# Will this change to a Trainium2 kernel pass its check?

The kernel runs 3 model parts in a row (ditxl, bertb, codegen350) on the 8 cores of one Trainium2 chip. It is written with Tile and Bass and kept as a source tree under src/, which a build step joins into one file. The check builds it, runs it in the instruction-level simulator with the race detector on, and compares the outputs with a reference. The source before the change passes.

## The change

~~~diff
--- a/src/ditxl/up.py
+++ b/src/ditxl/up.py
@@ -20,13 +20,14 @@
     t, s, act, n = k.t, k.s, k.act, c.CHUNKS[m]
     act.wait_ge(s.up_pe, 5 * u + m + 1)
     act.activation(t.d_hid[:n, m, :], k.bank(bank)[:n, :384], ACT.Gelu_apprx_tanh, bias=t.d_cols[:n, c.B_UP + m : c.B_UP + m + 1]).then_inc(s.up_act, 1)
-def late(k, m, bank):
+def late(k, m, bank, first=0, last_chunk=c.KC):
     t, s, pe, n = k.t, k.s, k.pe, c.CHUNKS[m]
     if m == 0:
         for p in range(c.PIECES):
             pe.wait_ge(getattr(s, f"x_h2_1{p}"), exchange.RECV)
         k.act.wait_ge(s.dn_pe, 9)
-    for j in range(c.KC):
+    for j in range(first, last_chunk):
         last = pe.matmul(k.bank(bank)[:n, :384], t.d_wup[:, j, 128 * m : 128 * m + n], t.d_h2a1[:, :, j, :], start=j == 0, stop=j == c.KC - 1)
-    last.then_inc(s.up_pe, 1)
+    if last_chunk == c.KC:
+        last.then_inc(s.up_pe, 1)
 
--- a/src/schedule.py
+++ b/src/schedule.py
@@ -60,20 +60,20 @@
     keys.turns(k, 0, (0, 4, 5))
     keys.turned(k, k.pe, 3)
     boproj.project(k)
-    up.late(k, 4, 2)
+    up.late(k, 4, 2, 0, 4)
     boproj.ln_start(k)
+    up.late(k, 4, 2, 4)
+    boproj.ln_end(k)
     k.pe.wait_ge(k.s.up_act, 8)
-    keys.turns(k, 3, (3,))
-    boproj.ln_end(k)
+    warm(k, 3, 3)
+    rot.ranks(k), rot.masks(k)
     k.act.preload_act_table(ACT.Gelu_apprx_tanh)
     up.gelu(k, 1, 3, 1), up.gelu(k, 1, 4, 2)
-    keys.turned(k, k.pe, 4)
     ff.up(k), ff.residual(k)
     k.act.preload_act_table_set("natural_log_exp_and_others")
-    keys.turns(k, 4, (6, 7))
+    keys.turns(k, 3, (6, 7))
     ff.down(k)
-    rot.ranks(k), rot.masks(k)
-    keys.turned(k, k.pe, 6)
+    keys.turned(k, k.pe, 5)
     ff.ln_start(k)
     down.down(k, 1, 0, 2)
     ff.ln_end(k)
@@ -84,13 +84,13 @@
     rot.rotation(k, 5)
     k.pe.wait_ge(k.s.bd_act, 5)
     k.pe.wait_ge(k.s.ro_act, 1)
-    keys.turns(k, 6, (6, 7, 0))
+    keys.turns(k, 5, (6, 7, 0))
     k.pe.wait_ge(k.s.ro_act, 2)
-    keys.turns(k, 9, (4,))
+    keys.turns(k, 8, (4,))
     k.pe.wait_ge(k.s.cr_dve, rot.COLUMNS)
-    keys.turns(k, 10, (5,))
-    keys.turned(k, k.pe, 9)
-    keys.turns(k, 11, (6,))
+    keys.turns(k, 9, (5,))
+    keys.turned(k, k.pe, 7)
+    keys.turns(k, 10, (6, 7))
     keys.turned(k, k.pe, 12)
     down.residual(k, 1)
 def codegen350(k):
--- a/src/stream_order.py
+++ b/src/stream_order.py
@@ -12,13 +12,13 @@
     g.rows(k)
     g.keys(k, 2)
     wait(s.x_mix0, RECV)
-    b.up(k, 0)
+    b.up(k, 0), b.up(k, 1)
     wait(s.at_pv, 2)
     wait(s.x_h2_02, RECV)
-    b.up(k, 1)
+    b.up(k, 2)
     wait(s.x_hand1, RECV)
     wait(s.op_pe, 10)
-    b.up(k, 2), b.up(k, 3), g.keys(k, 3), b.down(k, 0), g.keys(k, 0)
+    b.up(k, 3), g.keys(k, 3), b.down(k, 0), g.keys(k, 0)
     wait(s.x_bmix, RECV)
     b.down(k, 1), b.down(k, 2)
     wait(s.rd_pe, 3)
@@ -27,9 +27,8 @@
     g.qkv(k)
     wait(s.up_pe, 10)
     g.keys(k, 1)
-    wait(s.bu_pe, 3)
+    wait(s.x_hand_c, RECV)
     g.ff(k)
-    wait(s.x_hand_c, RECV)
     wait(s.bd_pe, 2)
     for i in range(4):
         g.values(k, i)
~~~

## Review

The change moves up.late, keys.turns and stream_order waits. What order do the calls in src/schedule.py have before the change?

~~~text
$ cat -n src/schedule.py | sed -n '1,80p'
1	from concourse import mybir
2	from src.bertb import ff, qkv as bqkv
3	from src.bertb import heads as bheads
4	from src.bertb import oproj as boproj
5	from src.bertb import out as bout
6	from src.codegen350 import ff as cff
7	from src.codegen350 import keys, rot, scores
8	from src.codegen350 import qkv as cqkv
9	from src import stream_order as stream
10	from src.codegen350.load import COUNTS
11	from src.plan import FIRST, LOADED, SECOND, SUM
12	from src.common import exchange, setup
13	from src.common.warm import warm
14	from src.ditxl import columns, down, heads, ln1, load, mod, oproj, out, own, qkv, up
15	BF, ACT = mybir.dt.bfloat16, mybir.ActivationFunctionType
16	def first_vectors(k):
17	    mod.silu(k)
18	    load.short_rows(k)
19	    columns.first_biases(k, 6)
20	    mod.first(k, 7)
21	    load.late_rows(k)
22	def start(k):
23	    k.act.preload_act_table_set("exp_and_others")
24	    setup.constants(k)
25	    load.early(k)
26	    qkv.fixed(k)
27	    mod.cond(k, 7)
28	    k.act.preload_act_table_set("natural_log_exp_and_others")
29	    ln1.ln1(k, lambda: first_vectors(k), lambda: mod.first_total(k, 7))
30	    mod.apply_first(k)
31	def ditxl(k):
32	    heads.run(k)
33	    oproj.send_mix(k)
34	    mod.second_total(k, 4)
35	    own.own_rows(k, 4)
36	    bqkv.columns(k, 4)
37	    oproj.project(k, 0), oproj.ln2_start(k, 0), oproj.ln2_end(k, 0), oproj.send_h2(k, 0)
38	    oproj.project(k, 1)
39	    up.up(k, 0)
40	    oproj.ln2_start(k, 1)
41	    up.up(k, 1)
42	    oproj.ln2_end(k, 1), oproj.send_h2(k, 1)
43	    k.act.preload_act_table(ACT.Gelu_apprx_tanh)
44	    up.up(k, 2)
45	    bqkv.fixed(k)
46	    down.residual(k, 0)
47	    down.down(k, 0, 0, 6)
48	    down.down(k, 0, 6, 9)
49	    down.total(k, 0, 0), bqkv.hand_over(k, 0)
50	    down.total(k, 0, 1), bqkv.hand_over(k, 1)
51	    for m in range(3):
52	        up.late(k, m, m + 1), up.gelu(k, 1, m, m + 1)
53	    k.act.preload_act_table_set("natural_log_exp_and_others")
54	def bertb(k):
55	    bqkv.products(k), bqkv.empty(k)
56	    bheads.run(k, lambda: (down.total(k, 0, 2), boproj.residual(k)))
57	    boproj.send_mix(k, 8)
58	    up.late(k, 3, 1)
59	    k.pe.wait_ge(k.s.at_mix, 8)
60	    keys.turns(k, 0, (0, 4, 5))
61	    keys.turned(k, k.pe, 3)
62	    boproj.project(k)
63	    up.late(k, 4, 2)
64	    boproj.ln_start(k)
65	    k.pe.wait_ge(k.s.up_act, 8)
66	    keys.turns(k, 3, (3,))
67	    boproj.ln_end(k)
68	    k.act.preload_act_table(ACT.Gelu_apprx_tanh)
69	    up.gelu(k, 1, 3, 1), up.gelu(k, 1, 4, 2)
70	    keys.turned(k, k.pe, 4)
71	    ff.up(k), ff.residual(k)
72	    k.act.preload_act_table_set("natural_log_exp_and_others")
73	    keys.turns(k, 4, (6, 7))
74	    ff.down(k)
75	    rot.ranks(k), rot.masks(k)
76	    keys.turned(k, k.pe, 6)
77	    ff.ln_start(k)
78	    down.down(k, 1, 0, 2)
79	    ff.ln_end(k)
80	    cqkv.hand_over(k)
~~~

The change moves rot.ranks and rot.masks before ff.up, and schedule.py line 7 imports rot from src/codegen350. What do ranks and masks wait on and which engines do they run on?

~~~text
$ cat -n src/codegen350/rot.py | sed -n '1,44p'
1	from src.common.kernel import ALU
2	from src.codegen350 import config as c
3	def ranks(k):
4	    t, s, dve = k.t, k.s, k.dve
5	    for arm in dve.switch_core_id(n=128):
6	        one = 1.0 if arm.logical % 8 == 0 else 0.0
7	        dve.memset(t.c_first[:], one).then_inc(s.cr_dve, 1)
8	        dve.memset(t.c_fr[:], one).then_inc(s.cr_dve, 1)
9	def masks(k):
10	    t, s, dve = k.t, k.s, k.dve
11	    for out, value in (
12	        (t.c_rot4[:], 0.0), (t.c_row[:, 0, :], 1.0), (t.c_row[:, 1, :], 0.0), (t.c_one[:], 1.0), (t.c_hrow[:, 0, 0:64], 1.0), (t.c_hrow[:, 1, 64:128], 1.0),
13	        (t.c_hrow[:, 0, 64:128], 0.0), (t.c_hrow[:, 1, 0:64], 0.0), (t.c_p[:], 0.0),
14	    ):
15	        dve.memset(out, value).then_inc(s.cr_dve, 1)
16	def rotation(k, bank):
17	    t, s, dve, pe = k.t, k.s, k.dve, k.pe
18	    dve.wait_ge(s.rows_c, 48)
19	    dve.wait_ge(s.cr_dve, 11)
20	    for h in range(2):
21	        for odd in range(2):
22	            at = slice(64 * h + odd, 64 * h + 32, 2)
23	            dve.tensor_copy(t.c_row[:, 0, at], t.c_cs[:, 0, :]).then_inc(s.cr_dve, 1)
24	            dve.tensor_scalar(t.c_row[:, 1, at], t.c_cs[:, 1, :], -1.0 if odd else 1.0, None, ALU.mult).then_inc(s.cr_dve, 1)
25	    pe.wait_ge(s.cr_dve, 19)
26	    ps = k.bank(bank)[:, 0:2]
27	    for i in range(2):
28	        last = pe.matmul(ps[:, i : i + 1], t.c_row[:, i, :], t.c_one[:], start=True, stop=True)
29	    last.then_inc(s.cr_pe, 1)
30	    pairs = t.ident[:].rearrange("p (a two) -> p a two", two=2)
31	    dve.wait_ge(s.cr_pe, 1)
32	    dve.tensor_copy(t.c_csc[:], ps).then_inc(s.cr_dve, 1)
33	    dve.tensor_copy(t.c_swap[:, :, 0], pairs[:, :, 1]).then_inc(s.cr_dve, 1)
34	    dve.tensor_copy(t.c_swap[:, :, 1], pairs[:, :, 0]).then_inc(s.cr_dve, 1)
35	    dve.wait_ge(s.cr_dve, 22)
36	    dve.tensor_scalar(t.c_swap[:], t.c_swap[:], t.c_csc[:, 1:2], None, ALU.mult).then_inc(s.cr_dve, 1)
37	    dve.wait_ge(s.cr_dve, 23)
38	    swapped = t.c_swap[:].rearrange("p a two -> p (a two)")
39	    dve.scalar_tensor_tensor(t.c_rot[:], t.ident[:], t.c_csc[:, 0:1], swapped, ALU.mult, ALU.add).then_inc(s.cr_dve, 1)
40	    dve.wait_ge(s.cr_dve, 24)
41	    for i in range(4):
42	        h, r = i // 2, i % 2
43	        dve.tensor_copy(t.c_rot4[:, i, 64 * r : 64 * r + 64], t.c_rot[:, 64 * h : 64 * h + 64]).then_inc(s.cr_dve, 1)
44	COLUMNS, ROT = 20, 28
~~~

The imports of schedule.py name src/plan.py. How are the memory plans of the three layers put together?

~~~text
$ cat -n src/plan.py | sed -n '1,49p'
1	from concourse import mybir
2	from src.common.arena import BASE, END, run
3	from src.bertb import plan as b
4	from src.codegen350 import plan as c
5	from src.ditxl import plan as d
6	BF, F32 = mybir.dt.bfloat16, mybir.dt.float32
7	f, z = "load", "cout"
8	CONST, at = run(
9	    0,
10	    ("ident", [128, 128], BF, f, z), ("ones", [128, 128], BF, f, z), ("ident_f", [128, 128], F32, f, z), ("eps6", [128, 1], F32, f, z), ("eps5", [128, 1], F32, f, z),
11	)
12	D_COLS, at = d.columns(at)
13	B_COLS, at = b.columns(at)
14	C_CONSTS, EARLY_AT = c.consts(at)
15	EARLY, MIDDLE_AT = d.early(EARLY_AT)
16	D_FF, b_ff_at = d.ff(EARLY_AT)
17	B_FF, k0_at = b.ff(b_ff_at)
18	K0, k0_end = c.key(k0_at, 0, "oproj")
19	B_ROUND0, round0_end = b.over_round0(EARLY_AT)
20	C_RECEIVED, received_end = c.received(round0_end)
21	C_WO, _ = c.wo(EARLY_AT)
22	C_WEIGHTS, weights_end = c.weights(b_ff_at)
23	MIDDLE, ROWS_AT = d.middle(MIDDLE_AT)
24	ff_at = MIDDLE_AT + 20736
25	B_OVER_WO, over_wo_end = b.over_wo(MIDDLE_AT)
26	V012, _ = c.values(MIDDLE_AT, 0, 1, 2)
27	V3, _ = c.values(b_ff_at + 18432, 3)
28	C_VALUES = C_RECEIVED + V012 + V3 + C_WO
29	B_OVER_UP, k1_at = b.over_up(ff_at)
30	K1, k1_end = c.key(k1_at, 1, "bup")
31	ROWS, FIRST_AT = d.rows(ROWS_AT)
32	B_ACTS, acts_end = b.acts(ROWS_AT)
33	B_FIRST, k2_at = b.first(FIRST_AT)
34	C_WQKV, _ = c.wqkv(FIRST_AT)
35	C_ACTS, c_acts_end = c.acts(FIRST_AT + 13824)
36	K2, k3_at = c.key(k2_at, 2, "load")
37	K3, end = c.key(k3_at, 3, "load")
38	PLAN = CONST + D_COLS + B_COLS + C_CONSTS + EARLY + D_FF + B_FF + C_VALUES + C_WEIGHTS + MIDDLE + B_ROUND0 + B_OVER_WO + B_OVER_UP
39	PLAN += C_WQKV + ROWS + B_ACTS + B_FIRST + C_ACTS + K0 + K1 + K2 + K3
40	FREE = END - BASE - end
41	assert received_end <= EARLY_AT + 2 * 6912 and k0_end <= MIDDLE_AT and weights_end <= k0_at and over_wo_end <= ff_at and k1_end <= ff_at + 10368
42	assert c_acts_end <= k2_at and acts_end <= FIRST_AT, (c_acts_end - k2_at, acts_end - FIRST_AT)
43	assert FREE >= 0, FREE
44	LOADED = {"late_v": {"c_v0", "c_v1", "c_v2", "c_v3", "c_wo"}}
45	LATE = LOADED["late_v"]
46	NEW = {"c_nmax", "c_mrow", "c_ps", "c_dd", "c_u", "c_mix", "c_part", "b_out"}
47	SUM = {"c_part", "c_pr", "c_blk", "c_y", "ident"}
48	FIRST = {n for n, *_ in PLAN} - LATE - NEW - SUM | {"ident"}
49	SECOND = NEW | LATE | {"c_sb", "c_nm", "c_p", "c_xm", "c_z", "c_v", "c_hid", "c_wdn", "c_hrow", "c_fr", "c_bdn", "ones", "ident", "b_y"}
~~~

src/plan.py line 3 imports src/bertb/plan.py. Where do the tiles of that layer lie, and until when are they live?

~~~text
$ cat -n src/bertb/plan.py | sed -n '1,34p'
1	from concourse import mybir
2	from src.common.arena import run
3	from src.bertb.config import D, E, FF, HC, KC, L, NT, ROWS, T
4	BF, F32 = mybir.dt.bfloat16, mybir.dt.float32
5	def columns(at):
6	    return run(at, ("b_rows", [ROWS, 128], BF, "load", "qkv"), ("b_cols", [128, ROWS], F32, "qkv", "cout"), ("b_up", [HC, 128], BF, "load", "bup"))
7	UP, DN = [128, KC, 768], [128, 6, D]
8	def first(at):
9	    return run(
10	        at,
11	        ("b_wqkv", [128, 3, KC, 128], BF, "load", "bqkv"), ("b_wo", [128, KC, D], BF, "load", "boproj"), ("b_pT", [128, 2, NT, T], BF, "battn", "battn"),
12	        ("b_wup0", UP, BF, "load", "bup"), ("b_wup1", UP, BF, "load", "bup"),
13	    )
14	def ff(at):
15	    return run(at, ("b_wup2", UP, BF, "oproj", "bup"), ("b_wup3", UP, BF, "oproj", "bup"), ("b_wdn0", DN, BF, "oproj", "bdn"))
16	def over_round0(at):
17	    return run(at, ("b_wdn3", DN, BF, "bqkv", "bdn"))
18	def over_wo(at):
19	    return run(at, ("b_wdn1", DN, BF, "upc", "bdn"), ("b_wdn2", DN, BF, "upc", "bdn"), ("b_out", [L, D], BF, "bout", "bout"))
20	def over_up(at):
21	    return run(at, ("b_hid", [128, HC, L], BF, "bup", "bdn"), ("b_x1b", [128, KC, L], F32, "bup", "bdn"))
22	def acts(at):
23	    ch = [128, KC, L]
24	    return run(
25	        at,
26	        ("b_xa", [128, 8, KC, L], BF, "upc", "bqkv"),
27	        *((f"b_{n}{h}", [128, T], BF, "upc", "battn") for n in ("qT", "kT") for h in range(2)),
28	        ("b_vT", [128, T], BF, "bqkv", "bqkv"), ("b_vA", [128, NT, 2, E + 1], BF, "upc", "battn"),
29	        ("b_nmax", [128, 2 * NT], BF, "battn", "battn"), ("b_rec", [128, NT, 1], F32, "battn", "battn"),
30	        ("b_mix", [128, NT, 128], BF, "battn", "battn"), ("b_mr", [L, 8, 128], BF, "upc", "boproj"), ("b_mT", ch, BF, "boproj", "boproj"),
31	        ("b_xb", ch, F32, "bqkv", "boproj"), ("b_r", ch, F32, "boproj", "bdn"), ("b_rb", ch, BF, "boproj", "bdn"), ("b_c", ch, BF, "boproj", "bdn"),
32	        ("b_sq", ch, BF, "boproj", "bdn"), ("b_rstd", [128, L], F32, "boproj", "bdn"), ("b_t", ch, BF, "boproj", "bdn"),
33	        ("b_x1", ch, BF, "boproj", "bdn"), ("b_y", ch, BF, "bdn", "bout"),
34	    )
~~~

src/plan.py line 4 imports src/codegen350/plan.py. Where do the tiles for feed-forward and rotation lie?

~~~text
$ cat -n src/codegen350/plan.py | sed -n '1,38p'
1	from concourse import mybir
2	from src.common.arena import run
3	from src.codegen350.config import B, D, E, KC, PIECE, XC
4	BF, F32 = mybir.dt.bfloat16, mybir.dt.float32
5	CACHE = [128, PIECE, 128]
6	def consts(at):
7	    f, z = "load", "cout"
8	    return run(
9	        at,
10	        ("c_rot", [128, 128], BF, f, z), ("c_rot4", [128, 4, 128], BF, f, z), ("c_swap", [128, 64, 2], BF, f, z), ("c_row", [1, 2, 128], F32, f, z), ("c_cs", [1, 2, 16], BF, f, z),
11	        ("c_one", [1, 1], F32, f, z), ("c_csc", [128, 2], F32, f, z), ("c_hrow", [1, 2, 128], BF, f, z),
12	        ("c_first", [128, 1], F32, f, z), ("c_fr", [1, B], BF, f, z), ("c_bdn", [1, D], BF, f, z),
13	    )
14	def key(at, i, first):
15	    return run(at, (f"c_k{i}", CACHE, BF, first, "cattn"))
16	def received(at):
17	    return run(at, ("c_ya", [128, 8, XC, 48], BF, "boproj", "cqkv"))
18	def values(at, *pieces):
19	    return run(at, *((f"c_v{i}", CACHE, BF, "bout", "cattn") for i in pieces))
20	def wo(at):
21	    return run(at, ("c_wo", [128, 2, D], BF, "bout", "cout"))
22	def wqkv(at):
23	    return run(at, ("c_wqkv", [128, 3, KC, 128], BF, "bup", "cqkv"))
24	def weights(at):
25	    return run(at, ("c_wup", [128, KC, 512], BF, "bdn", "cattn"), ("c_wdn", [128, 4, D], BF, "bdn", "cout"))
26	def acts(at):
27	    f, x, h = "bdn", [128, XC, B], [128, B]
28	    return run(
29	        at,
30	        ("c_x", x, BF, "bout", "cout"), ("c_c", x, BF, "cqkv", "cqkv"), ("c_sq", x, BF, "cqkv", "cqkv"), ("c_rstd", h, F32, "cqkv", "cqkv"),
31	        ("c_t", x, BF, "cqkv", "cqkv"), ("c_hT", [128, KC, B], BF, "cqkv", "cattn"),
32	        ("c_q", h, BF, "cqkv", "cattn"), ("c_k", h, BF, "cqkv", "cattn"), ("c_v", [64, 2, B], BF, "cqkv", "cattn"), ("c_qbd", [128, 4, B], BF, "cqkv", "cattn"),
33	        ("c_z", [64, 2, B], BF, "cqkv", "cattn"), ("c_sb", [128, 2, B], BF, "cattn", "cattn"), ("c_nm", [B, 2], F32, "cattn", "cattn"),
34	        ("c_nmax", [B, 2], BF, "cattn", "cattn"), ("c_mrow", [1, 2, B], BF, "cattn", "cattn"), ("c_p", [128, 4, B], BF, f, "cattn"),
35	        ("c_ps", [128, 2, B], F32, "cattn", "cattn"), ("c_dd", [128, 2, B], F32, "cattn", "cattn"), ("c_u", [64, 2, B], F32, "cattn", "cattn"), ("c_mix", [128, 2, B], BF, "cattn", "cout"),
36	        ("c_hid", [128, 4, B], BF, "cattn", "cout"), ("c_xm", x, BF, "cqkv", "cout"), ("c_part", [B, D], BF, "cout", "cout"),
37	        ("c_pr", [B, 8, 128], BF, "cqkv", "cout"), ("c_blk", [B, 128], BF, "cout", "cout"), ("c_y", [B, 8, 128], BF, "cqkv", "cout"),
38	    )
~~~

The hazards are bank 2 accumulating through ln_start and the dropped bu_pe wait. What sizes and slot numbers does the config file of the second layer give?

~~~text
$ grep -rnE . src/bertb/config.py
1:D, T, E, FF = 768, 384, 64, 3072
2:KC, NT, L = 6, 3, 48
3:AUG = 64
4:SCALE = 0.125
5:EPS = 1e-5
6:HC = 24
7:def pair(rank):
8:    return rank if rank < 6 else rank - 6
9:B_V, B_O, G_A, B_A, B_DOWN, G_M, B_M, B_Q, B_K = 0, 6, 12, 18, 24, 30, 36, 42, 44
10:C_GA, C_BA, C_UP, C_DOWN, ROWS = 46, 54, 62, 66, 74
11:BROWS, WQKV, WO = 18, 20, 23
12:WUP, WDN = (25, 26, 27, 28), (30, 32, 33, 34)
~~~

The plan of the third layer takes its sizes from src/codegen350/config.py. Which values does it give?

~~~text
$ grep -rnE '^' src/codegen350/config.py
1:D, B, E = 1024, 96, 64
2:KC, XC = 8, 6
3:SUMS = [0, 1, 2, 3, 4, 5, 0, 1]
4:SCALE = 0.125
5:EPS = 1e-5
6:PIECE = 24
7:GROUP = 8
8:KEYS = (31, 35, 24, 29)
~~~

The calls boproj.project, ln_start and ln_end surround the split up.late. Which banks and waits do they use?

~~~text
$ cat -n src/bertb/oproj.py | sed -n '1,44p'
1	from src.common import exchange
2	from src.common.kernel import ALU, BF
3	from src.common.norm_t import Norm, affine, center, copies, mean_pe, scaled, variance
4	from src.common.stream import RING
5	from src.bertb import config as c
6	TURN, GROUP, STATS = 0, (4, 5), (6, 7)
7	def residual(k):
8	    t, s, dve = k.t, k.s, k.dve
9	    dve.wait_ge(s.rd_dve, 7)
10	    dve.wait_ge(s.bc_dve, 1)
11	    dve.tensor_tensor(t.b_xb[:], t.d_y[:, 0, : c.KC, :], t.b_cols[:, c.B_O : c.B_O + 6].unsqueeze(2).to_broadcast([128, c.KC, c.L]), ALU.add).then_inc(s.bo_dve, 1)
12	def send_mix(k, at_mix):
13	    k.pool.wait_ge(k.s.at_mix, at_mix)
14	    exchange.scatter(k, k.t.b_mr[:], k.t.b_mix[:], k.s.x_bmix, "R (S b) i f -> S (i b) R f")
15	def project(k):
16	    t, s, pe, dve = k.t, k.s, k.pe, k.dve
17	    ps = k.bank(TURN, dt=BF)[:, : c.KC * c.L].rearrange("p (f l) -> p f l", l=c.L)
18	    pe.wait_ge(s.x_bmix, exchange.RECV)
19	    for f in range(c.KC):
20	        last = pe.transpose(ps[:, f, :], t.b_mr[:, f, :], t.ident[: c.L, : c.L])
21	    last.then_inc(s.bo_pe, 1)
22	    dve.wait_ge(s.bo_pe, 1)
23	    dve.tensor_tensor(t.b_mT[:], ps, t.b_cols[:, c.B_V : c.B_V + 6].unsqueeze(2).to_broadcast([128, c.KC, c.L]), ALU.add).then_inc(s.bo_dve, 1)
24	    pe.wait_ge(k.ring[c.WO % RING], 16 * (c.WO // RING + 1))
25	    pe.wait_ge(s.bo_dve, 2)
26	    for g in range(2):
27	        out = k.bank(GROUP[g])[:, : 3 * c.L]
28	        for m in range(3):
29	            f = 3 * g + m
30	            for j in range(c.KC):
31	                last = pe.matmul(out[:, c.L * m : c.L * m + c.L], t.b_wo[:, j, 128 * f : 128 * f + 128], t.b_mT[:, j, :], start=j == 0, stop=j == c.KC - 1)
32	        last.then_inc(s.bo_pe, 1)
33	        dve.wait_ge(s.bo_pe, 2 + g)
34	        f = slice(3 * g, 3 * g + 3)
35	        dve.tensor_tensor(t.b_r[:, f, :], out.rearrange("p (f l) -> p f l", l=c.L), t.b_xb[:, f, :], ALU.add).then_inc(s.bo_dve, 1)
36	def ln(k):
37	    t, s = k.t, k.s
38	    return Norm(t.b_r[:], t.b_rb[:], t.b_c[:], t.b_sq[:], t.b_rstd[:], t.b_t[:], t.eps5[:], c.D, STATS, (s.bo_pe, s.bo_dve, s.bo_act), {"pe": 3, "dve": 2, "act": 0})
39	def ln_start(k):
40	    m = ln(k)
41	    copies(k, m, 2), mean_pe(k, m, 2), center(k, m, 2)
42	def ln_end(k):
43	    m, t = ln(k), k.t
44	    variance(k, m, 2), scaled(k, m, 2), affine(k, m, 2, t.b_x1[:], t.b_cols[:, c.G_A : c.G_A + 6], t.b_cols[:, c.B_A : c.B_A + 6])
~~~

The change drops keys.turned before ff.up. Which banks and semaphores does ff use?

~~~text
$ cat -n src/bertb/ff.py | sed -n '1,63p'
1	from src.common.kernel import ACT, ALU
2	from src.common.norm_t import Norm, affine, center, copies, mean_pe, scaled, variance
3	from src.common.stream import RING
4	from src.bertb import config as c
5	UP, DOWN, STATS = (3, 0, 1), (4, 5), (6, 7)
6	PER = c.HC // 3
7	def up(k):
8	    t, s, pe, act = k.t, k.s, k.pe, k.act
9	    pe.wait_ge(s.rows_u, 16)
10	    at = lambda q, i: k.bank(UP[q])[:, c.L * i : c.L * i + c.L]
11	    for q in range(3):
12	        if q == 2:
13	            pe.wait_ge(s.up_act, 9)
14	        for i in range(PER):
15	            m = PER * q + i
16	            pe.matmul(at(q, i), t.b_up[:], t.ident[: c.HC, m : m + 1].to_broadcast([c.HC, c.L]), start=i == 0, stop=False, skip_group_check=True)
17	    for q in range(3):
18	        for i in range(PER):
19	            m = PER * q + i
20	            if m % 6 == 0:
21	                n = c.WUP[m // 6]
22	                w = (t.b_wup0, t.b_wup1, t.b_wup2, t.b_wup3)[m // 6]
23	                pe.wait_ge(k.ring[n % RING], 16 * (n // RING + 1))
24	            for j in range(c.KC):
25	                if m == 0:
26	                    pe.wait_ge(s.bo_dve, 7 + j)
27	                last = pe.matmul(at(q, i), w[:, j, 128 * (m % 6) : 128 * (m % 6) + 128], t.b_x1[:, j, :], start=False, stop=j == c.KC - 1, skip_group_check=True)
28	        last.then_inc(s.bu_pe, 1)
29	        act.wait_ge(s.bu_pe, q + 1)
30	        act.activation(t.b_hid[:, PER * q : PER * q + PER, :], k.bank(UP[q])[:, : PER * c.L].rearrange("p (m l) -> p m l", l=c.L), ACT.Gelu_apprx_tanh).then_inc(s.bu_act, 1)
31	def residual(k):
32	    t, s, dve = k.t, k.s, k.dve
33	    dve.wait_ge(s.bo_dve, 12)
34	    dve.tensor_tensor(t.b_x1b[:], t.b_x1[:], t.b_cols[:, c.B_DOWN : c.B_DOWN + 6].unsqueeze(2).to_broadcast([128, c.KC, c.L]), ALU.add).then_inc(s.bd_dve, 1)
35	def down(k):
36	    t, s, pe, dve = k.t, k.s, k.pe, k.dve
37	    for q in range(3):
38	        pe.wait_ge(s.bu_act, q + 1)
39	        for n in ((0, 1), (2,), (3,))[q]:
40	            n = c.WDN[n]
41	            pe.wait_ge(k.ring[n % RING], 16 * (n // RING + 1))
42	        for f in range(c.KC):
43	            out = k.bank(DOWN[f // 3])[:, c.L * (f % 3) : c.L * (f % 3) + c.L]
44	            for j in range(PER * q, PER * q + PER):
45	                w = (t.b_wdn0, t.b_wdn1, t.b_wdn2, t.b_wdn3)[j // 6]
46	                last = pe.matmul(out, w[:, j % 6, 128 * f : 128 * f + 128], t.b_hid[:, j, :], start=j == 0 and f % 3 == 0, stop=j == c.HC - 1, skip_group_check=True)
47	            if q == 2 and f % 3 == 2:
48	                last.then_inc(s.bd_pe, 1)
49	    dve.wait_ge(s.bd_dve, 1)
50	    for g in range(2):
51	        dve.wait_ge(s.bd_pe, g + 1)
52	        f = slice(3 * g, 3 * g + 3)
53	        out = k.bank(DOWN[g])[:, : 3 * c.L].rearrange("p (f l) -> p f l", l=c.L)
54	        dve.tensor_tensor(t.b_r[:, f, :], out, t.b_x1b[:, f, :], ALU.add).then_inc(s.bd_dve, 1)
55	def ln(k):
56	    t, s = k.t, k.s
57	    return Norm(t.b_r[:], t.b_rb[:], t.b_c[:], t.b_sq[:], t.b_rstd[:], t.b_t[:], t.eps5[:], c.D, STATS, (s.bd_pe, s.bd_dve, s.bd_act), {"pe": 2, "dve": 1, "act": 0})
58	def ln_start(k):
59	    m = ln(k)
60	    copies(k, m, 2), mean_pe(k, m, 2), center(k, m, 2)
61	def ln_end(k):
62	    m, t = ln(k), k.t
63	    variance(k, m, 2), scaled(k, m, 2), affine(k, m, 2, t.b_y[:], t.b_cols[:, c.G_M : c.G_M + 6], t.b_cols[:, c.B_M : c.B_M + 6])
~~~

A heavier hazard appeared: rot.masks clears c_p, a tile of acts placed at FIRST_AT + 13824. Does run place tiles back to back, and with what rounding?

~~~text
$ cat -n src/common/arena.py | sed -n '1,27p'
1	from types import SimpleNamespace
2	from concourse import mybir
3	BASE, END = 16512, 229344
4	BANK = 512
5	BANKS = 8
6	PHASES = ["load", "ln1", "qkv", "attn", "oproj", "upc", "dnc", "upn", "bqkv", "battn", "dnn", "nout", "boproj", "bup", "bdn", "bout", "cqkv", "cattn", "cout"]
7	SIZE = {mybir.dt.bfloat16: 2, mybir.dt.float32: 4}
8	def nbytes(shape, dtype):
9	    n = SIZE[dtype]
10	    for d in shape[1:]:
11	        n *= d
12	    return -(-n // 32) * 32
13	def run(at, *entries):
14	    plan = []
15	    for name, shape, dtype, first, last in entries:
16	        plan.append((name, shape, dtype, at, first, last))
17	        at += nbytes(shape, dtype)
18	    return plan, at
19	def check(plan):
20	    rows = [(n, o, o + nbytes(s, d), PHASES.index(a), PHASES.index(z)) for n, s, d, o, a, z in plan]
21	    for i, (n, o, e, a, z) in enumerate(rows):
22	        assert BASE + e <= END and a <= z, (n, e)
23	        for m, p, f, b, y in rows[:i]:
24	            assert e <= p or f <= o or z < b or y < a, f"{n} and {m} share bytes in one phase"
25	def place_all(nc, plan):
26	    check(plan)
27	    return SimpleNamespace(**{n: nc.alloc_sbuf_tensor_at(n, list(s), d, offset=BASE + o) for n, s, d, o, _, _ in plan})
~~~

The weights c_wup and c_wdn lie over b_wup2 and b_wup3, and their load now waits for x_hand_c in place of bu_pe 3. schedule.py line 80 calls cqkv.hand_over. What does hand_over wait for before it sends?

~~~text
$ cat -n src/codegen350/qkv.py | sed -n '1,35p'
1	from src.common import exchange
2	from src.common.kernel import ALU
3	from src.common.norm_t import Norm, affine, center, mean_pe, scaled, variance
4	from src.codegen350 import config as c
5	BANKS = {"q": 0, "k": 4, "v": 5, "qr": 1, "kr": 2}
6	STATS = (6, 7)
7	def hand_over(k):
8	    k.pool.wait_ge(k.s.bd_dve, 11)
9	    exchange.gather(k, k.t.c_ya[:], k.t.b_y[:], k.s.x_hand_c, "R p k l -> S p R k l")
10	def ln(k):
11	    t, s = k.t, k.s
12	    base = {"pe": 0, "dve": 1, "act": -1}
13	    return Norm(t.c_x[:], t.c_x[:], t.c_c[:], t.c_sq[:], t.c_rstd[:], t.c_t[:], t.eps5[:], c.D, STATS, (s.cl_pe, s.cl_dve, s.cl_act), base, c.SUMS)
14	def ln_start(k):
15	    t, s, m = k.t, k.s, ln(k)
16	    k.dve.wait_ge(s.x_hand_c, exchange.RECV)
17	    for i in range(2):
18	        k.dve.tensor_copy(t.c_x[:, :, 48 * i : 48 * i + 48], t.c_ya[:, 6 + i, :, :]).then_inc(s.cl_dve, 1)
19	    k.pe.wait_ge(s.cl_dve, 2)
20	    mean_pe(k, m, 1), center(k, m, 1)
21	def ln_end(k):
22	    t, s, m = k.t, k.s, ln(k)
23	    variance(k, m, 1), scaled(k, m, 1)
24	    affine(k, m, 1, t.c_hT[:], t.b_cols[:, 46:54], t.b_cols[:, 54:62], [j % c.XC for j in range(c.KC)])
25	    k.dve.tensor_scalar(t.c_xm[:], t.c_x[:], t.c_first[:], None, ALU.mult).then_inc(s.cl_dve, 1)
26	def products(k):
27	    t, s, pe, dve, act = k.t, k.s, k.pe, k.dve, k.act
28	    for i, n in enumerate("qkv"):
29	        ps = k.bank(BANKS[n])[:, : c.B]
30	        if i == 0:
31	            pe.wait_ge(s.late_q, 48)
32	        for j in range(c.KC):
33	            if i == 0:
34	                pe.wait_ge(s.cl_dve, 5 + j)
35	            last = pe.matmul(ps, t.c_wqkv[:, i, j, :], t.c_hT[:, j, :], start=j == 0, stop=j == c.KC - 1)
~~~

The lines of rot.py show masks without a wait of its own. Which waits of the DVE on bu_pe, bd_pe, bu_act or cr_dve, and which other uses of c_p and b_wup0, does src/ hold?

~~~text
$ grep -rnE 'bu_pe|bd_pe|bu_act|cr_dve|c_p\b|b_wup0|late_f' src
src/schedule.py:90:    k.pe.wait_ge(k.s.cr_dve, rot.COLUMNS)
src/schedule.py:100:    k.pe.wait_ge(k.s.cr_dve, rot.ROT)
src/common/sems.py:9:    "rows_b rows_u bc_pe bc_dve bf_dve x_hand0 x_hand1 bq_pe bq_act bq_dve x_bmix bo_pe bo_dve bo_act bu_pe bu_act bd_pe bd_dve bd_act br_pe br_act x_y1_0"
src/common/sems.py:12:    "rows_c cr_pe cr_dve ck_pe ck_act ck_dve x_hand_c cl_pe cl_dve cl_act cq_pe cq_dve cq_act cs_pe cs_dve cs_act cf_pe cf_act cf_dve x_part x_out"
src/common/sems.py:14:NAMES = ["su_pool", "su_fix", "enda", "got0", "end", "got1", "end2", "late_q", "late_f", "late_v", "sent", "sent_h2", "sent_ff", "sent0", "own0", "sent1", "own1", "at_pe", "at_max", "at_row", "at_exp", "at_pv", "at_mix", *DITXL, *BERTB, *CODEGEN350, *STREAM]
src/plan.py:49:SECOND = NEW | LATE | {"c_sb", "c_nm", "c_p", "c_xm", "c_z", "c_v", "c_hid", "c_wdn", "c_hrow", "c_fr", "c_bdn", "ones", "ident", "b_y"}
src/stream_order.py:30:    wait(s.bu_pe, 3)
src/stream_order.py:33:    wait(s.bd_pe, 2)
src/bertb/ff.py:22:                w = (t.b_wup0, t.b_wup1, t.b_wup2, t.b_wup3)[m // 6]
src/bertb/ff.py:28:        last.then_inc(s.bu_pe, 1)
src/bertb/ff.py:29:        act.wait_ge(s.bu_pe, q + 1)
src/bertb/ff.py:30:        act.activation(t.b_hid[:, PER * q : PER * q + PER, :], k.bank(UP[q])[:, : PER * c.L].rearrange("p (m l) -> p m l", l=c.L), ACT.Gelu_apprx_tanh).then_inc(s.bu_act, 1)
src/bertb/ff.py:38:        pe.wait_ge(s.bu_act, q + 1)
src/bertb/ff.py:48:                last.then_inc(s.bd_pe, 1)
src/bertb/ff.py:51:        dve.wait_ge(s.bd_pe, g + 1)
src/bertb/ff.py:57:    return Norm(t.b_r[:], t.b_rb[:], t.b_c[:], t.b_sq[:], t.b_rstd[:], t.b_t[:], t.eps5[:], c.D, STATS, (s.bd_pe, s.bd_dve, s.bd_act), {"pe": 2, "dve": 1, "act": 0})
src/bertb/plan.py:12:        ("b_wup0", UP, BF, "load", "bup"), ("b_wup1", UP, BF, "load", "bup"),
src/bertb/load.py:25:    up, dn = (t.b_wup0, t.b_wup1, t.b_wup2, t.b_wup3)[i], (t.b_wdn0, t.b_wdn1, t.b_wdn2, t.b_wdn3)[i]
src/codegen350/ff.py:9:        pe.wait_ge(s.late_f, 32)
src/codegen350/plan.py:34:        ("c_nmax", [B, 2], BF, "cattn", "cattn"), ("c_mrow", [1, 2, B], BF, "cattn", "cattn"), ("c_p", [128, 4, B], BF, f, "cattn"),
src/codegen350/scores.py:53:        act.activation(t.c_p[at, 2 * h : 2 * h + 2, :], ps[at, 2 * h : 2 * h + 2, :], ACT.Exp, scale=c.SCALE).then_inc(s.cs_act, 1)
src/codegen350/scores.py:62:        last = pe.matmul(den, t.ones[:], by_head(t.c_p[:])[:, :, r, :], start=r == 0, stop=r == 1)
src/codegen350/scores.py:66:        last = pe.matmul(out[:, :, b], v, t.c_p[:, :, b], start=True, stop=True)
src/codegen350/load.py:19:        k.sp.dma_start(dst[:], k.ins["codegen350_w_" + n].rearrange("(k p) n -> p k n", p=128)).then_inc(k.s.late_f, 16)
src/codegen350/rot.py:7:        dve.memset(t.c_first[:], one).then_inc(s.cr_dve, 1)
src/codegen350/rot.py:8:        dve.memset(t.c_fr[:], one).then_inc(s.cr_dve, 1)
src/codegen350/rot.py:13:        (t.c_hrow[:, 0, 64:128], 0.0), (t.c_hrow[:, 1, 0:64], 0.0), (t.c_p[:], 0.0),
src/codegen350/rot.py:15:        dve.memset(out, value).then_inc(s.cr_dve, 1)
src/codegen350/rot.py:19:    dve.wait_ge(s.cr_dve, 11)
src/codegen350/rot.py:23:            dve.tensor_copy(t.c_row[:, 0, at], t.c_cs[:, 0, :]).then_inc(s.cr_dve, 1)
src/codegen350/rot.py:24:            dve.tensor_scalar(t.c_row[:, 1, at], t.c_cs[:, 1, :], -1.0 if odd else 1.0, None, ALU.mult).then_inc(s.cr_dve, 1)
src/codegen350/rot.py:25:    pe.wait_ge(s.cr_dve, 19)
src/codegen350/rot.py:32:    dve.tensor_copy(t.c_csc[:], ps).then_inc(s.cr_dve, 1)
src/codegen350/rot.py:33:    dve.tensor_copy(t.c_swap[:, :, 0], pairs[:, :, 1]).then_inc(s.cr_dve, 1)
src/codegen350/rot.py:34:    dve.tensor_copy(t.c_swap[:, :, 1], pairs[:, :, 0]).then_inc(s.cr_dve, 1)
src/codegen350/rot.py:35:    dve.wait_ge(s.cr_dve, 22)
src/codegen350/rot.py:36:    dve.tensor_scalar(t.c_swap[:], t.c_swap[:], t.c_csc[:, 1:2], None, ALU.mult).then_inc(s.cr_dve, 1)
src/codegen350/rot.py:37:    dve.wait_ge(s.cr_dve, 23)
src/codegen350/rot.py:39:    dve.scalar_tensor_tensor(t.c_rot[:], t.ident[:], t.c_csc[:, 0:1], swapped, ALU.mult, ALU.add).then_inc(s.cr_dve, 1)
src/codegen350/rot.py:40:    dve.wait_ge(s.cr_dve, 24)
(41 lines in all)
~~~

The arena lines show back-to-back placement rounded to 32 bytes, and the grep shows no wait of the DVE on bu_pe and its wait on bd_pe at ff.py line 51. The masks call now stands before that wait, so c_p and b_wup0 decide. Does the check report the unordered clear and reads?

## Verdict

1. The change splits up.late, replaces a key turn by warm(3, 3), renumbers turns, loads b_wup1 and b_wup2 earlier, delays c_wup, and moves rot.masks before ff.up.
2. Banks of the split: late uses bank 2, the norm 6 and 7 (oproj.py line 6). That hazard is closed.
3. Streams: c_wup and c_wdn lie over b_wup2 and b_wup3. x_hand_c follows bd_dve 11 on the sender (qkv.py line 8), after ff.down. This hazard is likely closed if the gather includes the own core.
4. The heaviest hazard is c_p. From FIRST_AT, b_wup0 spans 4608 + 9216 + 4608 = 18432 to 27648. c_p starts at 13824 + 9280 = 23104 and ends at 23872, inside b_wup0 (src/bertb/plan.py lines 11 to 12, src/codegen350/plan.py lines 30 to 34).
5. Before, masks stood after ff.down, whose DVE waits for bd_pe 1 and 2 (ff.py line 51) come after the PE reads. The phase check sees c_p as starting in bdn, so the build does not object.
6. Now the DVE memset (rot.py line 15) runs after ln_end, while ff.up reads b_wup0 (line 27) after bo_dve 7 + j, raised before the memset. Nothing orders them: data race.

Forecast: data race.

## The check

~~~text
tile_stack_ditxl_bertb_codegen350.py: 43 modules, 1822 lines
E   concourse.bass_interp.WorkerRaceCondition: Worker process crashed during simulation: 1 (exit code 1), 2 (exit code 1), 3 (exit code 1), 4 (exit code 1), 5 (exit code 1), 6 (exit code 1), 7 (exit code 1), 8 (exit code 1)
E   Worker 1 raised bass_rust.RaceCondition: Single-core race (core 0)
E   WRITE(timed_kernel/c_p_237) without proper synchronization with prior op READ(timed_kernel/b_wup0_220) which is PE instruction #1010, but this WRITE is only synchronized with PE instructions through #979.
E   Prior Instruction I-3643 :  PE Matmult wait:S[bo_dve]>=10 out=[dt.float32@banks_set+1536:[[4096, 128], [1, 48]]] in=[dt.bfloat16@timed_kernel/b_x1_215_set+144:[[288, 128], [1, 48]], dt.bfloat16@timed_kernel/b_wup0_220_set+2304:[[4608, 128], [1, 128]]] start_tensor_calc=False stop_tensor_calc=False tile_size=(128, 128) tile_position=(0, 0)  layer=timed_kernel
E   Current Instruction I-3603 : DVE Memset out=[dt.uint32@timed_kernel/c_p_237_set:[[192, 128], [1, 192]]] mode=Const constant=0  update:S[cr_dve]++1 layer=timed_kernel
E   Prior READ AP: PhysicalAccessPattern(ap=[[4608, 128], [1, 128]], offset=2304, dtype=dt.bfloat16, dynamic_ap_info=None, memref='timed_kernel/b_wup0_220', memsetref='timed_kernel/b_wup0_220_set', shape_register=None, bass_ap=None)
E   Current WRITE AP: PhysicalAccessPattern(ap=[[192, 128], [1, 192]], offset=0, dtype=dt.uint32, dynamic_ap_info=None, memref='timed_kernel/c_p_237', memsetref='timed_kernel/c_p_237_set', shape_register=None, bass_ap=None)
E   Shadow view of prior READ:1786
E   Shadow view of current WRITE:1832
E   Prior Instruction Traceback:
E     File "test_sim_stack_ditxl_bertb_codegen350.py", line 1161, in test_tile_stack_ditxl_bertb_codegen350
E       _rtest()
E     File "test_sim_stack_ditxl_bertb_codegen350.py", line 867, in test_tile_stack_ditxl_bertb_codegen350
E       _ret = tile_stack_ditxl_bertb_codegen350_kernel(tc, ins, outs)
E     File "src/main.py:27, in tile_stack_ditxl_bertb_codegen350_kernel
E       schedule__program(k)
E     File "src/schedule.py:137, in schedule__program
E       schedule__bertb(k)
E     File "src/schedule.py:72, in schedule__bertb
E       bertb_ff__up(k), bertb_ff__residual(k)
E     File "src/bertb/ff.py:27, in bertb_ff__up
E       last = pe.matmul(at(q, i), w[:, j, 128 * (m % 6) : 128 * (m % 6) + 128], t.b_x1[:, j, :], start=False, stop=j == bertb_config__KC - 1, skip_group_check=True)
E   Current Instruction Traceback:
E     File "test_sim_stack_ditxl_bertb_codegen350.py", line 1161, in test_tile_stack_ditxl_bertb_codegen350
E       _rtest()
E     File "test_sim_stack_ditxl_bertb_codegen350.py", line 867, in test_tile_stack_ditxl_bertb_codegen350
E       _ret = tile_stack_ditxl_bertb_codegen350_kernel(tc, ins, outs)
E     File "src/main.py:27, in tile_stack_ditxl_bertb_codegen350_kernel
E       schedule__program(k)
E     File "src/schedule.py:137, in schedule__program
E       schedule__bertb(k)
E     File "src/schedule.py:69, in schedule__bertb
E       codegen350_rot__ranks(k), codegen350_rot__masks(k)
E     File "src/codegen350/rot.py:15, in codegen350_rot__masks
E       dve.memset(out, value).then_inc(s.cr_dve, 1)
E   caused by RuntimeError: in instruction I-3603: OpDebugInfo(OpDebugInfoData { op_name: None, tensorizer_id: None, filename: Some("tile_stack_ditxl_bertb_codegen350.py"), lineno: Some(890), bass_funcname: Some("codegen350_rot__masks"), kernel_name: Some("test_tile_stack_ditxl_bertb_codegen350:timed_kernel"), 
E   (The other workers' errors are in this exception's `raised`, and on stderr.)
1 failed
~~~

## Finding the cause

The check answered that the clear of c_p at rot.py line 15 races with the read of b_wup0 at ff.py line 27, as the placement indicated. Does ordering that single clear behind the bd_pe waits of ff.down cure it, and does anything else raise?

The message names the DVE memset of c_p (src/codegen350/rot.py line 15, called from src/schedule.py line 69) against the PE matmul that reads b_wup0 (src/bertb/ff.py line 27, called from line 72). Both tiles share SBUF bytes: c_p lies at FIRST_AT + 23104 to 23872, b_wup0 at FIRST_AT + 18432 to 27648. The memset is synchronized with the PE through instruction 979, and the read is instruction 1010. Before the change rot.masks stood after ff.down, where ff.py line 51 makes the DVE wait for bd_pe 1 and 2, which the PE raises after its reads in ff.up. The change moved rot.ranks and rot.masks ahead of ff.up, so the clear lost that wait. The other memsets of rot.py write the constants, which lie in their own region.

~~~diff
--- a/src/codegen350/rot.py
+++ b/src/codegen350/rot.py
@@ -10,9 +10,11 @@
     t, s, dve = k.t, k.s, k.dve
     for out, value in (
         (t.c_rot4[:], 0.0), (t.c_row[:, 0, :], 1.0), (t.c_row[:, 1, :], 0.0), (t.c_one[:], 1.0), (t.c_hrow[:, 0, 0:64], 1.0), (t.c_hrow[:, 1, 64:128], 1.0),
-        (t.c_hrow[:, 0, 64:128], 0.0), (t.c_hrow[:, 1, 0:64], 0.0), (t.c_p[:], 0.0),
+        (t.c_hrow[:, 0, 64:128], 0.0), (t.c_hrow[:, 1, 0:64], 0.0),
     ):
         dve.memset(out, value).then_inc(s.cr_dve, 1)
+def clear(k):
+    k.dve.memset(k.t.c_p[:], 0.0).then_inc(k.s.cr_dve, 1)
 def rotation(k, bank):
     t, s, dve, pe = k.t, k.s, k.dve, k.pe
     dve.wait_ge(s.rows_c, 48)
--- a/src/schedule.py
+++ b/src/schedule.py
@@ -73,6 +73,7 @@
     k.act.preload_act_table_set("natural_log_exp_and_others")
     keys.turns(k, 3, (6, 7))
     ff.down(k)
+    rot.clear(k)
     keys.turned(k, k.pe, 5)
     ff.ln_start(k)
     down.down(k, 1, 0, 2)
~~~

The race between c_p and b_wup0 should go away, because the clear follows the DVE waits for bd_pe. The count cr_dve still reaches 11 before rotation, from 2 + 8 + 1 increments. The check likely passes; the remaining risk is the earlier load of b_wup2.

~~~text
tile_stack_ditxl_bertb_codegen350.py: 43 modules, 1825 lines
Relative error of output 0 in the simulator: 2.491e-03
Relative error of output 1 in the simulator: 5.698e-03
Relative error of output 2 in the simulator: 7.306e-03
1 passed
~~~

The fix was run again with one part left out at a time (lines of the changed kernel):
- src/codegen350/rot.py:13: needed; without it: E   concourse.bass_interp.WorkerRaceCondition: Worker process crashed during simulation: 1 (exit code 1), 2 (exit code 1), 3 (exit code 1), 4 (exit code 1), 5 (exit code 1), 6 (exit code 1), 7 (exit c
- src/codegen350/rot.py:16: needed; without it: 
- src/schedule.py:76: needed; without it: E   concourse._compat.FailWithoutRetryException: tile_critical(done=...) section critical_252_layers (traced at src/schedule.py:133): no instruction of the body reads or writes timed_kernel/c_p_237: n

## Why

The tiles c_p and b_wup0 share SBUF bytes. The change moved rot.masks in src/schedule.py from after ff.down to before ff.up, so the DVE memset of c_p (src/codegen350/rot.py line 15) stood ahead of the DVE waits for bd_pe at src/bertb/ff.py line 51. The matmuls at ff.py line 27 that read b_wup0 were then unordered with it, and the run raised RaceCondition on that WRITE and READ. Moving the c_p clear alone to just after ff.down, with the other memsets left early, let the check pass, so the stream and key-turn changes did not need undoing.

In these runs the clear of c_p raced with the reads of b_wup0 when it stood before ff.up on the DVE, and held when it stood after the bd_pe waits of ff.down.

Read before the verdict: src/schedule.py:1-80, src/codegen350/rot.py:1-44, src/plan.py:1-49, src/bertb/plan.py:1-34, src/codegen350/plan.py:1-38, src/bertb/oproj.py:1-44, src/bertb/ff.py:1-63, src/common/arena.py:1-27, src/codegen350/qkv.py:1-35.
